# Will this change to a Trainium2 kernel pass its check?

The kernel runs 3 model parts in a row (beit, dsv2, gptneo) on the 8 cores of one Trainium2 chip. It is written with Tile and Bass and kept as a source tree under src/, which a build step joins into one file. The check builds it, runs it in the instruction-level simulator with the race detector on, and compares the outputs with a reference. The source before the change passes.

## The change

~~~diff
--- a/src/beit/attention.py
+++ b/src/beit/attention.py
@@ -18,17 +18,21 @@
         for n in tiles:
             q = slice(n // 2 * 128, n // 2 * 128 + 128)
             nc.tensor.matmul(arena.bank(SCORES[n % 4]), t.qT[own[n % 2], q], t.kT[own[n % 2], :], start=False, stop=True).then_inc(s.pe, 1)
-    def mix(_):
+    def mix(i):
+        q = slice(i * 128, (i + 1) * 128)
         for r in range(4):
             for h in range(2):
-                mm = nc.tensor.matmul(arena.banks[4][own[h], :], t.v[:, r, own[h]], t.pt[:, h, r, :], start=r == 0, stop=r == 3)
+                mm = nc.tensor.matmul(arena.banks[4][own[h], q], t.v[:, r, own[h]], t.pt[:, h, r, q], start=r == 0, stop=r == 3)
         mm.then_inc(s.pe, 1)
-    def leave(_):
-        nc.scalar.activation(t.mixT[:], arena.bank(4), ACT.Identity, bias=c.cols_a[:, bv:bv + 1], scale=1.0).then_inc(s.act, 1)
+    def leave(i):
+        q = slice(i * 128, (i + 1) * 128)
+        nc.scalar.activation(t.mixT[:, q], arena.bank(4)[:, q], ACT.Identity, bias=c.cols_a[:, bv:bv + 1], scale=1.0).then_inc(s.act, 1)
+    of_v = []
     nc.tensor.wait_ge(s.dve, at[2] - 1)
     nc.tensor.wait_ge(s.act, at[1])
     at, left = attend(nc, arena, c, s, at, [512] * 8, SCORES, 2, scores, t.p, t.small[:, 8:40], (3, 7),
-                      lambda n: t.pt[:, n % 2, :, n // 2 * 128:n // 2 * 128 + 128], (0, 2, 4, 6), {0: (8, (6, 7))}, mix, leave,
-                      None, lambda n, pe, act: values(nc, arena, t, s, n, pe, act))
+                      lambda n: t.pt[:, n % 2, :, n // 2 * 128:n // 2 * 128 + 128], (0, 2, 4, 6),
+                      {0: (5, (0, 1)), 1: (6, (2, 3)), 2: (7, (4, 5)), 3: (8, (6, 7))}, mix, leave,
+                      (5, 6), lambda n, pe, act: values(nc, arena, t, s, n, pe, act, of_v))
     return at
 
--- a/src/beit/qkv.py
+++ b/src/beit/qkv.py
@@ -31,17 +31,20 @@
     nc.scalar.wait_ge(s.dve, dve + 1)
     nc.scalar.activation(t.kT[:], arena.bank(5), ACT.Identity, bias=c.cols_a[:, bk:bk + 1], scale=1.0).then_inc(s.act, 1)
     return pe + 4, act + 1, dve + 3, pool
-def values(nc, arena, t, s, r, pe, act):
+def values(nc, arena, t, s, r, pe, act, of_v):
     if r == 0:
         load = NUMBER["beit.wv"]
         nc.tensor.wait_ge(s.ring[load % RING], 16 * (load // RING + 1))
-    if r > 3:
+    if r == 4:
+        nc.scalar.wait_ge(s.pe, of_v[0])
+        nc.scalar.copy(t.v[:, :, :], arena.bank(5).rearrange("p (r e) -> p r e", r=4)).then_inc(s.act, 1)
+        return pe, act + 1
+    if r > 4:
         return pe, act
     mm = accumulate(nc, arena.bank(5)[:, r * 128:(r + 1) * 128], ((t.hT[:, k, r * 128:(r + 1) * 128], t.wv[:, k, :]) for k in range(8)))
     if r < 3:
         return pe, act
     mm.then_inc(s.pe, 1)
-    nc.scalar.wait_ge(s.pe, pe + 1)
-    nc.scalar.copy(t.v[:, :, :], arena.bank(5).rearrange("p (r e) -> p r e", r=4)).then_inc(s.act, 1)
-    return pe + 1, act + 1
+    of_v.append(pe + 1)
+    return pe + 1, act
 
--- a/src/beit/stages.py
+++ b/src/beit/stages.py
@@ -13,8 +13,13 @@
     nc.scalar.preload_act_table_set("natural_log_exp_and_others")
     done = {}
     with k.tc.tile_critical(name="loads_in", done=done):
+        consts.load_first(nc, c, s, k.ins)
         k.load(done, "beit.x0", "beit.hank1")
+        consts.load_columns(nc, c, s, k.ins)
         k.on_sp = nc.sync.partition_id()
+        nc.sync.nop().then_inc(s.sp, 1)
+        nc.scalar.nop().then_inc(s.act, 1)
+        done.update({(s.sp, 10): [c.rows_a[:], c.rows_b[:]], (s.act, 1): [c.first[:]]})
     with k.tc.tile_critical(name="pid_dve", done={(s.dve, 1): []}):
         k.on_dve = nc.vector.partition_id()
         nc.vector.nop().then_inc(s.dve, 1)
@@ -23,19 +28,18 @@
     with k.tc.tile_critical(name="own", done=done):
         out_proj.choose(nc, c, t, s, k.on_dve)
         done[(s.dve, 2)] = [t.sel[:], c.eye[:]]
-        k.pid = nc.gpsimd.partition_id()
-        nc.gpsimd.nop().then_inc(s.pool, 1)
-        done[(s.pool, 1)] = []
 def vectors(k):
     arena, c, s, t, done = k.arena, k.c, k.s, k.b, {}
     with k.tc.tile_critical(name="beit_vec", done=done):
         at = out_proj.vectors(k.nc, arena, c, t, s)
         settle(done, s, at, [t.lsa, t.lsr, t.bls, c.cols_a, c.ones, arena.banks[3]])
 def own_rows(k):
-    t, done = k.b, {}
+    nc, s, t, done = k.nc, k.s, k.b, {}
     with k.tc.tile_critical(name="beit_own", done=done):
-        out_proj.own_rows(k.nc, k.arena, t).then_inc(k.s.pe, 1)
-        done[(k.s.pe, 1)] = [t.sel[:], t.x[:], k.arena.banks[5][:]]
+        out_proj.own_rows(nc, k.arena, t).then_inc(s.pe, 1)
+        k.pid = nc.gpsimd.partition_id()
+        nc.gpsimd.nop().then_inc(s.pool, 1)
+        done.update({(s.pe, 1): [t.sel[:], t.x[:], k.arena.banks[5][:]], (s.pool, 1): []})
 def attention(k):
     nc, tc, arena, c, s, t = k.nc, k.tc, k.arena, k.c, k.s, k.b
     done = {}
@@ -45,8 +49,6 @@
         sp = stream.own(nc, s, done, dsv2_loads.own_tiles(k.d, k.ins, k.on_sp), k.d.wkvo, sp)
         k.load(done, "beit.wo", "dsv2.grow", sp)
         warm(nc, arena, c, 5, 12)
-        consts.load_first(nc, c, s, k.ins)
-        consts.load_columns(nc, c, s, k.ins)
         at = norm_in.run(nc, arena, c, t, s)
         done.update({(s.dve, at[2] + 1): [c.cols_a[:]], (s.dve, at[2] + 3): [c.cols_b[:]]})
         at = qkv.run(nc, arena, c, t, s, at)
@@ -64,7 +66,7 @@
         done = {}
         with tc.tile_critical(name="beit_out", done=done):
             nc.sync.wait_ge(s.pe, 1)
-            k.load(done, "beit.wdn", "dsv2.wg2")
+            k.load(done, "beit.wdn", "dsv2.lift")
             warm(nc, arena, c, 6, 8)
             at = out_proj.project(nc, arena, c, t, s)
             warm(nc, arena, c, 6, 8)
@@ -81,7 +83,7 @@
         done = {}
         with tc.tile_critical(name="beit_mlp", done=done):
             nc.sync.wait_ge(s.pe, 1)
-            k.load(done, "dsv2.wg0", "dsv2.wg0")
+            k.load(done, "dsv2.wg0", "gptneo.k1")
             warm(nc, arena, c, 6, 6)
             at = mlp.up(nc, arena, c, t, s)
             done[(s.pe, at[0])] = [t.wup[:], *[x[:] for x in mlp.landing(t)]]
--- a/src/common/consts.py
+++ b/src/common/consts.py
@@ -49,7 +49,7 @@
     for group, rows, sem in (("a", c.rows_a, s.cols_a), ("b", c.rows_b, s.cols_b)):
         at = 0
         for key, n in COLUMNS[group]:
-            nc.scalar.dma_start(rows[at:at + n, :], ins[key][:].rearrange("(k p) -> k p", p=P)).then_inc(sem, 16)
+            nc.sync.dma_start(rows[at:at + n, :], ins[key][:].rearrange("(k p) -> k p", p=P)).then_inc(sem, 16)
             at += n
 def load_first(nc, c, s, ins):
     for n, key in enumerate(("beit_g_a", "beit_b_a")):
--- a/src/common/order.py
+++ b/src/common/order.py
@@ -2,9 +2,9 @@
     "beit.x0", "beit.x1", "beit.x2", "beit.x3", "beit.wq", "beit.wk", "beit.wv", "beit.hank0", "beit.hank1",
     "dsv2.wqr", "beit.wo", "beit.wup",
     "beit.bor", "beit.lsr", "dsv2.cos", "dsv2.sin", "dsv2.grow",
-    "beit.wdn", "dsv2.lift", "dsv2.wg2",
-    "dsv2.wg0",
-    "gptneo.k0", "gptneo.k1", "dsv2.wo", "dsv2.wu0", "dsv2.wu2",
+    "beit.wdn", "dsv2.lift",
+    "dsv2.wg0", "dsv2.wo", "gptneo.k0", "gptneo.k1",
+    "dsv2.wu0", "dsv2.wg2", "dsv2.wu2",
     "dsv2.wg1", "dsv2.wu1", "dsv2.sg1", "dsv2.su1", "dsv2.wd0", "dsv2.wd1", "dsv2.wd2", "dsv2.wd3",
     "gptneo.wq", "gptneo.wk", "gptneo.wv", "gptneo.v0", "gptneo.v1", "gptneo.wo",
 )
--- a/src/common/softmax.py
+++ b/src/common/softmax.py
@@ -44,8 +44,8 @@
                 pe += form((n + 1) // group + ahead - 1)
             if fill is not None:
                 pe, act = fill(n, pe, act)
-            if idle is not None:
-                warm(nc, arena, c, idle, 1)
+            if idle is not None and n >= idle[1]:
+                warm(nc, arena, c, idle[0], 1)
         for h, ready in due:
             nc.scalar.wait_ge(s.pe, ready)
             leave(h)
@@ -71,6 +71,8 @@
             if n == last:
                 for i in tiles:
                     nc.tensor.wait_ge(*evac[i])
+                if h - 1 in left:
+                    nc.tensor.wait_ge(s.act, left[h - 1])
                 mix(h)
                 pe += 1
                 due.append((h, pe))
--- a/src/dsv2/stages.py
+++ b/src/dsv2/stages.py
@@ -14,8 +14,6 @@
     with tc.collective(replica_groups=EVERY, shared_outs=[x[:] for x in (t.lat, t.mix0, t.mix1)], sems=3) as cc:
         done = {}
         with tc.tile_critical(name="dsv2_entry", done=done):
-            nc.sync.wait_ge(s.pe, 3)
-            k.load(done, "gptneo.k0", "dsv2.wu2")
             warm(nc, arena, c, 4, 8)
             at = latents.norm(nc, arena, c, t, s)
             query.piece(nc, arena, t, 0)
@@ -32,6 +30,8 @@
         beit.rows(k)
         done = {}
         with tc.tile_critical(name="dsv2_mix", done=done):
+            nc.sync.wait_ge(s.pe, 1)
+            k.load(done, "dsv2.wu0", "dsv2.wu2")
             at = lift.run(nc, arena, c, t, s, k.on_dve)
             at, first = mix.run(nc, arena, c, t, s, at)
             done[(s.act, first)] = [t.mixs0[:]]
~~~

## Review

The diff alters attend's idle test, adds a wait on left[h - 1] before mix, and passes new trigger tuples from src/beit/attention.py. This look at src/common/softmax.py asks in which order attend issues form, fill, mix and leave, and which counts it assigns to the ACT and PE increments.

~~~text
$ cat -n src/common/softmax.py | sed -n '1,80p'
1	from concourse import mybir
2	from src.common.pe import turn
3	from src.common.warm import warm
4	ALU = mybir.AluOpType
5	ACT = mybir.ActivationFunctionType
6	AX = mybir.AxisListType
7	def attend(nc, arena, c, s, at, widths, ring, group, scores, p, m, turned, dst, on_act, after, mix, leave, idle=None, fill=None):
8	    pe, act, dve, pool = at
9	    count, ahead = len(widths), len(ring) // group
10	    of_scores, of_exp, evac, left, due = {}, {}, {}, {}, []
11	    def form(g):
12	        tiles = range(g * group, min((g + 1) * group, count))
13	        scores(tiles)
14	        for i, n in enumerate(tiles):
15	            of_scores[n] = pe + i + 1
16	        return len(tiles)
17	    for g in range(ahead):
18	        pe += form(g)
19	    for n in range(-1, count + 1):
20	        if n + 1 < count:
21	            sb, pn, k = arena.bank(ring[(n + 1) % len(ring)], widths[n + 1]), p[:, (n + 1) % 3, 0:widths[n + 1]], 4 * n + 4
22	            nc.vector.wait_ge(s.pe, of_scores[n + 1])
23	            nc.vector.tensor_reduce(m[:, k:k + 1], sb, AX.X, ALU.max, negate=True).then_inc(s.dve, 1)
24	            dve += 1
25	            nc.scalar.wait_ge(s.dve, dve)
26	            nc.scalar.activation(pn, sb, ACT.Exp, bias=m[:, k:k + 1], scale=1.0, accum_out=m[:, k + 1:k + 2]).then_inc(s.act, 1)
27	            act += 1
28	            of_exp[n + 1] = act
29	        if 0 <= n < count:
30	            pn, k, w = p[:, n % 3, 0:widths[n]], 4 * n, widths[n]
31	            nc.vector.wait_ge(s.act, of_exp[n])
32	            nc.vector.reciprocal(m[:, k + 2:k + 3], m[:, k + 1:k + 2]).then_inc(s.dve, 1)
33	            nc.vector.wait_ge(s.dve, dve + 1)
34	            nc.vector.tensor_scalar(pn, pn, m[:, k + 2:k + 3], None, ALU.mult).then_inc(s.dve, 1)
35	            dve += 2
36	            nc.tensor.wait_ge(s.dve, dve)
37	            if n >= 2:
38	                nc.tensor.wait_ge(*evac[n - 2])
39	            tp = arena.bank16(turned[n % 2])
40	            turn(nc, tp, (pn[:, r * 128:(r + 1) * 128] for r in range(w // 128)), c.eye).then_inc(s.pe, 1)
41	            pe += 1
42	            of_turn = pe
43	            if (n + 1) % group == 0 and n + 1 + (ahead - 1) * group < count:
44	                pe += form((n + 1) // group + ahead - 1)
45	            if fill is not None:
46	                pe, act = fill(n, pe, act)
47	            if idle is not None:
48	                warm(nc, arena, c, idle, 1)
49	        for h, ready in due:
50	            nc.scalar.wait_ge(s.pe, ready)
51	            leave(h)
52	            act += 1
53	            left[h] = act
54	        due = []
55	        if n >= 1:
56	            w = widths[n - 1]
57	            src = arena.bank16(turned[(n - 1) % 2])[:, 0:w].rearrange("p (r t) -> p r t", t=128)
58	            if n - 1 in on_act:
59	                nc.scalar.wait_ge(s.pe, before_turn)
60	                nc.scalar.copy(dst(n - 1), src).then_inc(s.act, 1)
61	                act += 1
62	                evac[n - 1] = (s.act, act)
63	            else:
64	                nc.vector.wait_ge(s.pe, before_turn)
65	                nc.vector.tensor_copy(dst(n - 1), src).then_inc(s.dve, 1)
66	                dve += 1
67	                evac[n - 1] = (s.dve, dve)
68	        if n >= 0:
69	            before_turn = of_turn
70	        for h, (last, tiles) in after.items():
71	            if n == last:
72	                for i in tiles:
73	                    nc.tensor.wait_ge(*evac[i])
74	                mix(h)
75	                pe += 1
76	                due.append((h, pe))
77	    for h, ready in due:
78	        nc.scalar.wait_ge(s.pe, ready)
79	        leave(h)
80	        act += 1
~~~

Lines 19 to 75 gave the order: exp n + 1, fill(n), due leaves, evac n - 1, mix. Hazard A: fill(4) copies t.v after exp 5, mix(0) at n = 5 waits for evac 0 and 1. Hazard B: the other attend callers' idle. Hazard C: bank 4's column blocks. This grep asks who calls attend and values, and which lines name t.v, idle or SCORES.

~~~text
$ grep -rnE 'attend\(|values\(|\bt\.v\b|idle|\bSCORES\b' src
src/gptneo/stages.py:50:def attend(k):
src/schedule.py:44:        gptneo.attend(k)
src/common/arena.py:15:assert all(a + n <= END - BASE for a, n in REGIONS.values())
src/common/consts.py:27:    for group in COLUMNS.values():
src/common/softmax.py:7:def attend(nc, arena, c, s, at, widths, ring, group, scores, p, m, turned, dst, on_act, after, mix, leave, idle=None, fill=None):
src/common/softmax.py:47:            if idle is not None:
src/common/softmax.py:48:                warm(nc, arena, c, idle, 1)
src/beit/stages.py:54:        settle(done, s, at, [t.x, t.h, t.hT, t.stats, t.aggr, t.small, t.wq, t.wk, t.wv, t.qT, t.kT, t.v, t.p, t.pt, t.mixT, t.hank,
src/beit/attention.py:8:SCORES = (0, 1, 2, 6)
src/beit/attention.py:17:            nc.tensor.matmul(arena.bank(SCORES[n % 4]), c.flip[:], t.hank[:, n % 2, lo:lo + 512], start=True, stop=False)
src/beit/attention.py:20:            nc.tensor.matmul(arena.bank(SCORES[n % 4]), t.qT[own[n % 2], q], t.kT[own[n % 2], :], start=False, stop=True).then_inc(s.pe, 1)
src/beit/attention.py:24:                mm = nc.tensor.matmul(arena.banks[4][own[h], :], t.v[:, r, own[h]], t.pt[:, h, r, :], start=r == 0, stop=r == 3)
src/beit/attention.py:30:    at, left = attend(nc, arena, c, s, at, [512] * 8, SCORES, 2, scores, t.p, t.small[:, 8:40], (3, 7),
src/beit/attention.py:32:                      None, lambda n, pe, act: values(nc, arena, t, s, n, pe, act))
src/beit/qkv.py:34:def values(nc, arena, t, s, r, pe, act):
src/beit/qkv.py:45:    nc.scalar.copy(t.v[:, :, :], arena.bank(5).rearrange("p (r e) -> p r e", r=4)).then_inc(s.act, 1)
src/dsv2/stages.py:38:            settle(done, s, at, [t.lat, t.latv, t.lift, t.kn, t.v, t.qn, t.qr, t.p, t.pt, t.small, t.mixs1, t.hT, t.resid, t.residg,
src/dsv2/lift.py:24:        empty(nc, s, False, t.v[:, j, :], out)
src/dsv2/attention.py:24:            mm = nc.tensor.matmul(out[:, r * 128:384], t.v[:, r, h * 128:(h + 1) * 128], t.pt[:, h, r, r * 128:384],
src/dsv2/attention.py:31:    (pe, act, dve, pool), left = attend(
src/build.py:68:        self.imports = list(dict.fromkeys([m for m, _, _ in self.names.values()] + list(self.modules.values())))
src/build.py:170:    for m in LOADED.values():
~~~

The read of src/common/softmax.py showed no wait in attend that names a fill's own count. From the diff's first hunk, this look at src/beit/attention.py asks which waits scores, the callbacks and the prologue carry, and which banks SCORES names.

~~~text
$ cat -n src/beit/attention.py | sed -n '1,50p'
1	from concourse import mybir
2	from src.beit.qkv import values
3	from src.common.consts import first_column
4	from src.common.order import NUMBER
5	from src.common.sems import RING
6	from src.common.softmax import attend
7	ACT = mybir.ActivationFunctionType
8	SCORES = (0, 1, 2, 6)
9	def run(nc, arena, c, t, s, at):
10	    bv = first_column("beit_b_v")
11	    own = (slice(0, 64), slice(64, 128))
12	    for n in (NUMBER["beit.hank0"], NUMBER["beit.hank1"]):
13	        nc.tensor.wait_ge(s.ring[n % RING], 16 * (n // RING + 1))
14	    def scores(tiles):
15	        for n in tiles:
16	            lo = 384 - 128 * (n // 2)
17	            nc.tensor.matmul(arena.bank(SCORES[n % 4]), c.flip[:], t.hank[:, n % 2, lo:lo + 512], start=True, stop=False)
18	        for n in tiles:
19	            q = slice(n // 2 * 128, n // 2 * 128 + 128)
20	            nc.tensor.matmul(arena.bank(SCORES[n % 4]), t.qT[own[n % 2], q], t.kT[own[n % 2], :], start=False, stop=True).then_inc(s.pe, 1)
21	    def mix(_):
22	        for r in range(4):
23	            for h in range(2):
24	                mm = nc.tensor.matmul(arena.banks[4][own[h], :], t.v[:, r, own[h]], t.pt[:, h, r, :], start=r == 0, stop=r == 3)
25	        mm.then_inc(s.pe, 1)
26	    def leave(_):
27	        nc.scalar.activation(t.mixT[:], arena.bank(4), ACT.Identity, bias=c.cols_a[:, bv:bv + 1], scale=1.0).then_inc(s.act, 1)
28	    nc.tensor.wait_ge(s.dve, at[2] - 1)
29	    nc.tensor.wait_ge(s.act, at[1])
30	    at, left = attend(nc, arena, c, s, at, [512] * 8, SCORES, 2, scores, t.p, t.small[:, 8:40], (3, 7),
31	                      lambda n: t.pt[:, n % 2, :, n // 2 * 128:n // 2 * 128 + 128], (0, 2, 4, 6), {0: (8, (6, 7))}, mix, leave,
32	                      None, lambda n, pe, act: values(nc, arena, t, s, n, pe, act))
33	    return at
~~~

Hazard A stays: PE waits before mix(0) are dve after tensor_scalar 5 (which needs nothing of ACT past exp 5), evac 3, 0 and 1; no line seen waits for fill(4)'s copy. Hazard B: src/dsv2/attention.py:31 is the other caller. This look asks what idle and after it passes to attend.

~~~text
$ cat -n src/dsv2/attention.py | sed -n '1,60p'
1	import concourse.bass as bass
2	from concourse import mybir
3	from src.common.consts import first_column
4	from src.common.softmax import attend
5	ALU = mybir.AluOpType
6	def residual(nc, c, t, s, pid):
7	    g = first_column("dsv2_g_m")
8	    nc.vector.tensor_copy(t.resid[:].unsqueeze(1), t.hT[:, bass.ds(pid % 4, 1), 2:8, :, :]).then_inc(s.dve, 1)
9	    nc.vector.wait_ge(s.dve, 1)
10	    for m in range(2):
11	        nc.vector.tensor_scalar(t.residg[:, m, :].rearrange("p (r c) -> p r c", r=6), t.resid[:, :, m, :],
12	                                c.cols_b[:, g + m:g + m + 1], None, ALU.mult)
13	def run(nc, arena, c, t, s, at):
14	    def scores(tiles):
15	        n = tiles[0]
16	        h, i = n // 3, n % 3
17	        q, out = slice(i * 128, (i + 1) * 128), arena.bank(n % 3, 128 * (i + 1))
18	        nc.tensor.matmul(out, t.qn[:, h, q], t.kn[:, h, 0:128 * (i + 1)], start=True, stop=False)
19	        nc.tensor.matmul(out[:, q], c.eye[:], c.mask[:], start=False, stop=False)
20	        nc.tensor.matmul(out, t.qr[:, h, q], t.lat[:, 2:4 + 2 * i, 4, :], start=False, stop=True).then_inc(s.pe, 1)
21	    def mix(h):
22	        out = arena.bank(5 + h, 384)
23	        for r in range(3):
24	            mm = nc.tensor.matmul(out[:, r * 128:384], t.v[:, r, h * 128:(h + 1) * 128], t.pt[:, h, r, r * 128:384],
25	                                  start=r == 0, stop=r == 2)
26	        mm.then_inc(s.pe, 1)
27	    def leave(h):
28	        nc.scalar.copy((t.mixs0, t.mixs1)[h][:], arena.bank(5 + h, 384)).then_inc(s.act, 1)
29	    nc.tensor.wait_ge(s.act, at[1])
30	    nc.tensor.wait_ge(s.dve, at[2])
31	    (pe, act, dve, pool), left = attend(
32	        nc, arena, c, s, at, [128, 256, 384] * 2, (0, 1, 2), 1, scores, t.p, t.small[:, 4:28], (4, 7),
33	        lambda n: t.pt[:, n // 3, 0:n % 3 + 1, n % 3 * 128:n % 3 * 128 + 128], (1, 4), {0: (3, (1, 2)), 1: (6, (4, 5))}, mix, leave)
34	    return (pe, act, dve, pool), left[0]
~~~

The attention source showed scores waiting for nothing. Hazards D and E are the moved loads and partition_id instructions, many of them in src/beit/stages.py. This look asks what each critical declares and how sync is ordered there.

~~~text
$ cat -n src/beit/stages.py | sed -n '1,80p'
1	from src.beit import attention as mix
2	from src.beit import finish, loads, mlp, norm_in, out_proj, qkv
3	from src.common import consts, stream
4	from src.common.exchange import EVERY, gather, scatter
5	from src.common.sems import settle
6	from src.common.warm import warm
7	from src.dsv2 import loads as dsv2_loads
8	from src.dsv2 import start as dsv2
9	def flat(x):
10	    return x[:].rearrange("p r k c -> p r (k c)")
11	def start(k):
12	    nc, c, s, t, d = k.nc, k.c, k.s, k.b, k.d
13	    nc.scalar.preload_act_table_set("natural_log_exp_and_others")
14	    done = {}
15	    with k.tc.tile_critical(name="loads_in", done=done):
16	        k.load(done, "beit.x0", "beit.hank1")
17	        k.on_sp = nc.sync.partition_id()
18	    with k.tc.tile_critical(name="pid_dve", done={(s.dve, 1): []}):
19	        k.on_dve = nc.vector.partition_id()
20	        nc.vector.nop().then_inc(s.dve, 1)
21	    consts.build(nc, c)
22	    done = {}
23	    with k.tc.tile_critical(name="own", done=done):
24	        out_proj.choose(nc, c, t, s, k.on_dve)
25	        done[(s.dve, 2)] = [t.sel[:], c.eye[:]]
26	        k.pid = nc.gpsimd.partition_id()
27	        nc.gpsimd.nop().then_inc(s.pool, 1)
28	        done[(s.pool, 1)] = []
29	def vectors(k):
30	    arena, c, s, t, done = k.arena, k.c, k.s, k.b, {}
31	    with k.tc.tile_critical(name="beit_vec", done=done):
32	        at = out_proj.vectors(k.nc, arena, c, t, s)
33	        settle(done, s, at, [t.lsa, t.lsr, t.bls, c.cols_a, c.ones, arena.banks[3]])
34	def own_rows(k):
35	    t, done = k.b, {}
36	    with k.tc.tile_critical(name="beit_own", done=done):
37	        out_proj.own_rows(k.nc, k.arena, t).then_inc(k.s.pe, 1)
38	        done[(k.s.pe, 1)] = [t.sel[:], t.x[:], k.arena.banks[5][:]]
39	def attention(k):
40	    nc, tc, arena, c, s, t = k.nc, k.tc, k.arena, k.c, k.s, k.b
41	    done = {}
42	    with tc.tile_critical(name="beit_in", done=done):
43	        nc.sync.wait_ge(s.pe, 1)
44	        sp = k.load(done, "dsv2.wqr", "dsv2.wqr")
45	        sp = stream.own(nc, s, done, dsv2_loads.own_tiles(k.d, k.ins, k.on_sp), k.d.wkvo, sp)
46	        k.load(done, "beit.wo", "dsv2.grow", sp)
47	        warm(nc, arena, c, 5, 12)
48	        consts.load_first(nc, c, s, k.ins)
49	        consts.load_columns(nc, c, s, k.ins)
50	        at = norm_in.run(nc, arena, c, t, s)
51	        done.update({(s.dve, at[2] + 1): [c.cols_a[:]], (s.dve, at[2] + 3): [c.cols_b[:]]})
52	        at = qkv.run(nc, arena, c, t, s, at)
53	        at = mix.run(nc, arena, c, t, s, at)
54	        settle(done, s, at, [t.x, t.h, t.hT, t.stats, t.aggr, t.small, t.wq, t.wk, t.wv, t.qT, t.kT, t.v, t.p, t.pt, t.mixT, t.hank,
55	                             t.gb, c.eye, c.flip, c.ones, c.first, c.rows_a, c.rows_b, c.eps6, *arena.banks])
56	def feed_forward(k):
57	    nc, tc, arena, c, s, t = k.nc, k.tc, k.arena, k.c, k.s, k.b
58	    land = [t.mixr, *mlp.landing(t), t.yall0, t.yall1, t.yall2, t.yall3, k.d.hT, k.d.rall, k.d.wkv]
59	    with tc.collective(replica_groups=EVERY, shared_outs=[x[:] for x in land], sems=15) as cc:
60	        scatter(cc, 0, t.mixr[:], t.mixT[:], "R p (S c) -> S p R c")
61	        own_rows(k)
62	        vectors(k)
63	        dsv2.fold_query(k)
64	        done = {}
65	        with tc.tile_critical(name="beit_out", done=done):
66	            nc.sync.wait_ge(s.pe, 1)
67	            k.load(done, "beit.wdn", "dsv2.wg2")
68	            warm(nc, arena, c, 6, 8)
69	            at = out_proj.project(nc, arena, c, t, s)
70	            warm(nc, arena, c, 6, 8)
71	            at = out_proj.norm(nc, arena, c, t, s, at)
72	            done.update({(s.act, at[1] - 1): [t.hs0[:]], (s.dve, at[2] - 1): [t.hs1[:]], (s.act, at[1]): [t.hs2[:]], (s.dve, at[2]): [t.hs3[:]]})
73	            at = out_proj.turn_residual(nc, arena, c, t, s, at)
74	            settle(done, s, at, [t.mixr, t.wo, t.lsa, t.bor, t.x1, t.stats, t.aggr, t.small, t.hn, t.x1bT, t.bls, c.eye, c.eye32, c.halves, c.ones,
75	                                 c.cols_a, c.eps6, *[arena.banks[i] for i in (0, 2, 3, 4, 5, 6, 7)]])
76	        for p, (dst, src) in enumerate(zip(mlp.landing(t), (t.hs0, t.hs1, t.hs2, t.hs3))):
77	            gather(cc, (1, 2, 13, 14)[p], flat(dst), src[:].rearrange("p k c -> p (k c)"), hold=p == 3)
78	        dsv2.tables(k)
79	        dsv2.fold_own(k)
80	        gather(cc, 12, k.d.wkv[:], k.d.wkvs[:])
~~~

The read of src/beit/attention.py confirmed bank 4 for mix and mixT for leave. For hazard A, this look at src/beit/qkv.py asks whether the copy of bank 5 into t.v is ordered with anything else.

~~~text
$ cat -n src/beit/qkv.py | sed -n '1,50p'
1	from concourse import mybir
2	from src.beit import config
3	from src.beit.norm_in import ON_ACT
4	from src.common.consts import first_column, keep_columns, turn_columns
5	from src.common.order import NUMBER
6	from src.common.pe import accumulate
7	from src.common.sems import RING
8	ALU = mybir.AluOpType
9	ACT = mybir.ActivationFunctionType
10	def run(nc, arena, c, t, s, at):
11	    pe, act, dve, pool = at
12	    bq, bk = first_column("beit_b_q"), first_column("beit_b_k")
13	    for n in (NUMBER["beit.wq"], NUMBER["beit.wk"]):
14	        nc.tensor.wait_ge(s.ring[n % RING], 16 * (n // RING + 1))
15	    for k in range(8):
16	        on_act = sum(j in ON_ACT for j in range(k + 1))
17	        nc.tensor.wait_ge(s.act, act - 4 + on_act)
18	        nc.tensor.wait_ge(s.dve, dve - 4 + k + 1 - on_act)
19	        for bank, w in ((4, t.wq), (5, t.wk)):
20	            mm = nc.tensor.matmul(arena.bank(bank), w[:, k, :], t.hT[:, k, :], start=k == 0, stop=k == 7)
21	            if k == 7:
22	                mm.then_inc(s.pe, 1)
23	    turn_columns(nc, arena, c, s, "a", 7)
24	    turn_columns(nc, arena, c, s, "b", 3)
25	    nc.vector.wait_ge(s.pe, pe + 3)
26	    keep_columns(nc, arena, c, s, "a", 7)
27	    nc.vector.wait_ge(s.dve, dve + 1)
28	    nc.vector.tensor_scalar(t.qT[:], arena.bank(4), c.cols_a[:, bq:bq + 1], config.SCALE, ALU.add, ALU.mult).then_inc(s.dve, 1)
29	    nc.vector.wait_ge(s.pe, pe + 4)
30	    keep_columns(nc, arena, c, s, "b", 3)
31	    nc.scalar.wait_ge(s.dve, dve + 1)
32	    nc.scalar.activation(t.kT[:], arena.bank(5), ACT.Identity, bias=c.cols_a[:, bk:bk + 1], scale=1.0).then_inc(s.act, 1)
33	    return pe + 4, act + 1, dve + 3, pool
34	def values(nc, arena, t, s, r, pe, act):
35	    if r == 0:
36	        load = NUMBER["beit.wv"]
37	        nc.tensor.wait_ge(s.ring[load % RING], 16 * (load // RING + 1))
38	    if r > 3:
39	        return pe, act
40	    mm = accumulate(nc, arena.bank(5)[:, r * 128:(r + 1) * 128], ((t.hT[:, k, r * 128:(r + 1) * 128], t.wv[:, k, :]) for k in range(8)))
41	    if r < 3:
42	        return pe, act
43	    mm.then_inc(s.pe, 1)
44	    nc.scalar.wait_ge(s.pe, pe + 1)
45	    nc.scalar.copy(t.v[:, :, :], arena.bank(5).rearrange("p (r e) -> p r e", r=4)).then_inc(s.act, 1)
46	    return pe + 1, act + 1
~~~

The grep listed src/common/consts.py, which the diff also changes by moving the column loads to nc.sync. For hazard D, this look asks which semaphores load_first and load_columns increment, how many DMAs there are, and where their waits stand.

~~~text
$ cat -n src/common/consts.py | sed -n '1,80p'
1	from concourse import mybir
2	from src.common.arena import BF16, F32, P
3	ALU = mybir.AluOpType
4	MASKED = -(2.0 ** 100)
5	TABLE = {
6	    "const.eye": ("const", 0, [P, P], BF16),
7	    "const.flip": ("const", 256, [P, P], BF16),
8	    "const.ones": ("const", 512, [P, P], BF16),
9	    "const.mask": ("const", 768, [P, P], BF16),
10	    "const.eye32": ("const", 1024, [P, P], F32),
11	    "const.ones32": ("const", 1536, [P, P], F32),
12	    "const.halves": ("const", 10240, [P, P], F32),
13	    "const.rows_a": ("const", 2048, [P, P], BF16),
14	    "const.rows_b": ("const", 2304, [P, P], BF16),
15	    "const.cols_a": ("const", 2560, [P, 64], F32),
16	    "const.cols_b": ("const", 2816, [P, 64], F32),
17	    "const.first": ("const", 3136, [P, 2, 8], BF16),
18	    "const.eps6": ("const", 3072, [P, 1], F32),
19	    "const.eps5": ("const", 3104, [P, 1], F32),
20	}
21	COLUMNS = {
22	    "a": [("beit_b_q", 1), ("beit_b_k", 1), ("beit_b_v", 1), ("beit_g_m", 8),
23	          ("beit_b_m", 8), ("beit_b_up", 4), ("beit_b_down", 8), ("beit_ls_m", 8), ("gptneo_b_o", 16)],
24	    "b": [("dsv2_g_a", 16), ("dsv2_g_c", 4), ("dsv2_g_m", 2), ("gptneo_g_a", 16), ("gptneo_b_a", 16)],
25	}
26	def first_column(name):
27	    for group in COLUMNS.values():
28	        at = 0
29	        for key, n in group:
30	            if key == name:
31	                return at
32	            at += n
33	    raise KeyError(name)
34	def build(nc, c):
35	    g = nc.gpsimd
36	    g.memset(c.ones[:], 1.0)
37	    g.memset(c.ones32[:], 1.0)
38	    g.affine_select(c.eye[:], c.ones[:], [[-1, P]], ALU.is_equal, 0.0, base=0, channel_multiplier=1)
39	    g.affine_select(c.flip[:], c.ones[:], [[1, P]], ALU.is_equal, 0.0, base=1 - P, channel_multiplier=1)
40	    g.affine_select(c.eye32[:], c.ones32[:], [[-1, P]], ALU.is_equal, 0.0, base=0, channel_multiplier=1)
41	    g.memset(c.halves[:], 0.0)
42	    for at in (-64, 0, 64):
43	        g.affine_select(c.halves[:], c.halves[:], [[-1, P]], ALU.not_equal, 0.5, base=at, channel_multiplier=1)
44	    g.memset(c.eps6[:], 1e-6)
45	    g.memset(c.eps5[:], 1e-5)
46	    g.memset(c.mask[:], 0.0)
47	    g.affine_select(c.mask[:], c.mask[:], [[-1, P]], ALU.is_ge, MASKED, base=0, channel_multiplier=1)
48	def load_columns(nc, c, s, ins):
49	    for group, rows, sem in (("a", c.rows_a, s.cols_a), ("b", c.rows_b, s.cols_b)):
50	        at = 0
51	        for key, n in COLUMNS[group]:
52	            nc.scalar.dma_start(rows[at:at + n, :], ins[key][:].rearrange("(k p) -> k p", p=P)).then_inc(sem, 16)
53	            at += n
54	def load_first(nc, c, s, ins):
55	    for n, key in enumerate(("beit_g_a", "beit_b_a")):
56	        nc.scalar.dma_start(c.first[:, n, :], ins[key][:].rearrange("(p k) -> p k", k=8)).then_inc(s.first, 16)
57	def turn_columns(nc, arena, c, s, group, bank):
58	    n = sum(n for _, n in COLUMNS[group])
59	    rows, sem = (c.rows_a, s.cols_a) if group == "a" else (c.rows_b, s.cols_b)
60	    nc.tensor.wait_ge(sem, 16 * len(COLUMNS[group]))
61	    nc.tensor.transpose(arena.bank16(bank)[:, 0:n], rows[0:n, :], c.eye[0:n, 0:n]).then_inc(s.pe, 1)
62	def keep_columns(nc, arena, c, s, group, bank):
63	    n = sum(n for _, n in COLUMNS[group])
64	    cols = c.cols_a if group == "a" else c.cols_b
65	    nc.vector.tensor_copy(cols[:, 0:n], arena.bank16(bank)[:, 0:n]).then_inc(s.dve, 1)
~~~

Those printed lines did not show how k.load issues loads. The diff reorders src/common/order.py, so hazard E is a ring count or a slot whose order changed. This grep asks which lines name k.load, s.ring, RING, the semaphore s.sp, on_sp or k.pid, and where load and settle are defined.

~~~text
$ grep -rnE 'k\.load\(|def load|s\.ring|RING|s\.sp\b|on_sp|k\.pid|def settle' src
src/gptneo/attention.py:3:from src.common.sems import RING
src/gptneo/attention.py:29:        nc.tensor.wait_ge(s.ring[load % RING], 16 * (load // RING + 1))
src/gptneo/weights.py:3:from src.common.sems import RING
src/gptneo/weights.py:7:    nc.tensor.wait_ge(s.ring[load % RING], 16 * (load // RING + 1))
src/gptneo/out_proj.py:5:from src.common.sems import RING
src/gptneo/out_proj.py:12:    nc.tensor.wait_ge(s.ring[load % RING], 16 * (load // RING + 1))
src/gptneo/loads.py:3:def loads(t, ins):
src/gptneo/qkv.py:4:from src.common.sems import RING
src/gptneo/qkv.py:10:    nc.tensor.wait_ge(s.ring[load % RING], 16 * (load // RING + 1))
src/schedule.py:23:    def load(self, done, first, last, at=0):
src/common/stream.py:2:from src.common.sems import RING
src/common/stream.py:7:        if n >= RING:
src/common/stream.py:8:            nc.sync.wait_ge(s.ring[n % RING], 16 * (n // RING))
src/common/stream.py:9:        nc.sync.dma_start(dst, src).then_inc(s.ring[n % RING], 16)
src/common/stream.py:10:        nc.sync.nop().then_inc(s.sp, 1)
src/common/stream.py:11:        done[(s.sp, at + i + 1)] = [tensor[:]]
src/common/stream.py:16:    nc.sync.nop().then_inc(s.sp, 1)
src/common/stream.py:17:    done[(s.sp, at + 1)] = [tensor[:]]
src/common/consts.py:48:def load_columns(nc, c, s, ins):
src/common/consts.py:54:def load_first(nc, c, s, ins):
src/common/sems.py:1:RING = 24
src/common/sems.py:8:        self.ring = [tc.alloc_semaphore(f"ring{i}") for i in range(RING)]
src/common/sems.py:9:def settle(done, s, at, tensors):
src/beit/stages.py:16:        k.load(done, "beit.x0", "beit.hank1")
src/beit/stages.py:17:        k.on_sp = nc.sync.partition_id()
src/beit/stages.py:26:        k.pid = nc.gpsimd.partition_id()
src/beit/stages.py:44:        sp = k.load(done, "dsv2.wqr", "dsv2.wqr")
src/beit/stages.py:45:        sp = stream.own(nc, s, done, dsv2_loads.own_tiles(k.d, k.ins, k.on_sp), k.d.wkvo, sp)
src/beit/stages.py:46:        k.load(done, "beit.wo", "dsv2.grow", sp)
src/beit/stages.py:67:            k.load(done, "beit.wdn", "dsv2.wg2")
src/beit/stages.py:84:            k.load(done, "dsv2.wg0", "dsv2.wg0")
src/beit/norm_in.py:4:from src.common.sems import RING
src/beit/norm_in.py:12:    nc.vector.wait_ge(s.ring[load % RING], 16 * (load // RING + 1))
src/beit/mlp.py:5:from src.common.sems import RING
src/beit/mlp.py:13:    nc.tensor.wait_ge(s.ring[load % RING], 16 * (load // RING + 1))
src/beit/mlp.py:33:    nc.tensor.wait_ge(s.ring[load % RING], 16 * (load // RING + 1))
src/beit/attention.py:5:from src.common.sems import RING
src/beit/attention.py:13:        nc.tensor.wait_ge(s.ring[n % RING], 16 * (n // RING + 1))
src/beit/out_proj.py:8:from src.common.sems import RING
src/beit/out_proj.py:26:        nc.tensor.wait_ge(s.ring[load % RING], 16 * (load // RING + 1))
(61 lines in all)
~~~

Hazard B is closed: src/dsv2/attention.py:31 leaves idle at None. Hazard D: load_first and load_columns keep their semaphores, 16 per DMA. Hazard E: src/schedule.py:23 defines load. This look asks how load is defined and in which order the stages are scheduled.

~~~text
$ cat -n src/schedule.py | sed -n '1,75p'
1	from src.beit import stages as beit
2	from src.common import consts, stream
3	from src.common.arena import Arena, Names
4	from src.common.sems import Sems
5	from src.dsv2 import stages as dsv2
6	from src.dsv2 import loads as dsv2_loads
7	from src.dsv2 import plan as dsv2_plan
8	from src.beit import loads as beit_loads
9	from src.beit import plan as beit_plan
10	from src.gptneo import loads as gptneo_loads
11	from src.gptneo import plan as gptneo_plan
12	from src.gptneo import stages as gptneo
13	class Kernel:
14	    def __init__(self, tc, ins, outs):
15	        self.tc, self.nc, self.ins, self.outs = tc, tc.nc, ins, outs
16	        self.arena = Arena(tc.nc)
17	        self.c = Names(self.arena, consts.TABLE)
18	        self.s = Sems(tc)
19	        self.b = Names(self.arena, beit_plan.TABLE)
20	        self.d = Names(self.arena, dsv2_plan.TABLE)
21	        self.g = Names(self.arena, gptneo_plan.TABLE)
22	        self.loads = beit_loads.loads(self.b, ins) | dsv2_loads.loads(self.d, ins) | gptneo_loads.loads(self.g, ins)
23	    def load(self, done, first, last, at=0):
24	        return stream.issue(self.nc, self.s, self.loads, done, first, last, at)
25	    def out(self, dst, src):
26	        self.nc.sync.dma_start(dst, src)
27	def run(tc, ins, outs):
28	    k = Kernel(tc, ins, outs)
29	    beit.start(k)
30	    beit.attention(k)
31	    beit.feed_forward(k)
32	    dsv2.attention(k)
33	    dsv2.experts(k)
34	    with dsv2.sums(k) as cc:
35	        dsv2.last_tokens(k, cc)
36	        dsv2.rows(k, 0)
37	        dsv2.spread(k, cc, 0)
38	        beit.output(k)
39	        dsv2.rows(k, 1)
40	        dsv2.spread(k, cc, 1)
41	        gptneo.begin(k)
42	        credits = dsv2.sent(k, cc, 0)
43	        dsv2.spread(k, cc, 2, credits)
44	        gptneo.attend(k)
45	        dsv2.sent(k, cc, 1)
46	        gptneo.sent(k, cc)
47	        dsv2.last_sum(k, cc)
48	        gptneo.output(k)
~~~

The stage source printed beit_in and beit_out, but not the dsv2 criticals where the diff moves the last loads. This look at src/dsv2/stages.py asks which waits and counts surround the new load of dsv2.wu0 through dsv2.wu2 and which tensors are settled there.

~~~text
$ cat -n src/dsv2/stages.py | sed -n '1,60p'
1	from contextlib import contextmanager
2	from src.beit import stages as beit
3	from src.beit.finish import row_tiles as beit_rows
4	from src.common.counts import Counts, finish
5	from src.common.exchange import EVERY, credit, gather, hold, scatter
6	from src.common.sems import settle
7	from src.common.warm import warm
8	from src.dsv2 import attention as mix
9	from src.dsv2.config import HALVES
10	from src.dsv2 import down as out_sums, experts as hidden, finish as total, latents, lift, out_proj, query
11	from src.gptneo import stages as gptneo
12	def attention(k):
13	    nc, tc, arena, c, s, t = k.nc, k.tc, k.arena, k.c, k.s, k.d
14	    with tc.collective(replica_groups=EVERY, shared_outs=[x[:] for x in (t.lat, t.mix0, t.mix1)], sems=3) as cc:
15	        done = {}
16	        with tc.tile_critical(name="dsv2_entry", done=done):
17	            nc.sync.wait_ge(s.pe, 3)
18	            k.load(done, "gptneo.k0", "dsv2.wu2")
19	            warm(nc, arena, c, 4, 8)
20	            at = latents.norm(nc, arena, c, t, s)
21	            query.piece(nc, arena, t, 0)
22	            query.piece(nc, arena, t, 1)
23	            at = latents.turn(nc, arena, c, t, s, at)
24	            done[(s.dve, at[2])] = [t.lsrc[:], arena.banks[0][:], arena.banks[5][:]]
25	            query.piece(nc, arena, t, 2)
26	            at = query.roots(nc, arena, c, t, s, at)
27	            done[(s.dve, at[2])] = [arena.banks[3][:]]
28	            at = query.last_piece(nc, arena, t, s, at)
29	            settle(done, s, at, [t.wqc, t.latn, t.ktmp, t.krot, t.kcs, t.small, t.hT, t.rall, t.rq, t.qn, t.qr, t.qtab,
30	                                 c.eye, c.ones, c.ones32, c.cols_b, c.eps6, *[arena.banks[i] for i in (1, 2, 4, 7)]])
31	        gather(cc, 2, beit.flat(t.lat), t.lsrc[:].rearrange("p k c -> p (k c)"))
32	        beit.rows(k)
33	        done = {}
34	        with tc.tile_critical(name="dsv2_mix", done=done):
35	            at = lift.run(nc, arena, c, t, s, k.on_dve)
36	            at, first = mix.run(nc, arena, c, t, s, at)
37	            done[(s.act, first)] = [t.mixs0[:]]
38	            settle(done, s, at, [t.lat, t.latv, t.lift, t.kn, t.v, t.qn, t.qr, t.p, t.pt, t.small, t.mixs1, t.hT, t.resid, t.residg,
39	                                 c.eye, c.mask, c.cols_b, *arena.banks])
40	        for h, (dst, src) in enumerate(((t.mix0, t.mixs0), (t.mix1, t.mixs1))):
41	            gather(cc, h, dst[:], src[:])
42	        for h in range(2):
43	            gptneo.keys(k, h)
44	def experts(k):
45	    nc, tc, arena, c, s, t = k.nc, k.tc, k.arena, k.c, k.s, k.d
46	    with tc.collective(replica_groups=EVERY, shared_outs=[x[:] for x in (t.xg0, t.xg1, t.ssall)], sems=4) as cc:
47	        done = {}
48	        with tc.tile_critical(name="dsv2_out", done=done):
49	            warm(nc, arena, c, 3, 3)
50	            at = out_proj.run(nc, arena, c, t, s)
51	            done.update({(s.dve, 1): [t.xgs0[:]], (s.dve, 2): [t.xgs1[:]], (s.dve, 5): [t.xgs2[:]], (s.dve, 7): [t.x2T[:]]})
52	            settle(done, s, at, [t.wo, t.mix0, t.mix1, t.resid, t.residg, t.sq, t.ssrow, c.ones, c.eye, c.cols_b,
53	                                 *[arena.banks[i] for i in (0, 1, 2, 3, 4)]])
54	        for i, tokens in enumerate(HALVES):
55	            gather(cc, i, t.xg0[:, :, tokens], (t.xgs0, t.xgs1)[i][:])
56	        gather(cc, 2, t.xg1[:], t.xgs2[:])
57	        gather(cc, 3, t.ssall[:], t.ssrow[:], "R p c -> S (R p) c")
58	    done = {}
59	    with tc.tile_critical(name="dsv2_x2rows", done=done):
60	        at = total.residual_rows(nc, arena, c, t, s)
~~~

The first grep named REGIONS in src/common/arena.py, and the diff names the moved loads. For hazard F, the memory of the loads now issued earlier, this grep asks at which region offsets the tables place their tensors.

~~~text
$ grep -rnE '"(dsv2|gptneo|beit)\.(wo|k0|k1|wg[0-2]|wu[0-2]|lift|p|pt|h|hT|x|x1|wup|wdn|mixr|hs[0-3]|x1bT|hn|yall[0-3]|act|wq|wk|wv|hank|qT|kT|v|lat|wqr|rall)": ?\(' src
src/gptneo/plan.py:5:    "gptneo.wq": ("raw", 16384, [128, 16, 256], BF16),
src/gptneo/plan.py:6:    "gptneo.wk": ("attn", 0, [128, 16, 256], BF16),
src/gptneo/plan.py:7:    "gptneo.wv": ("attn", 8192, [128, 16, 256], BF16),
src/gptneo/plan.py:8:    "gptneo.wo": ("attn", 16384, [128, 2, 2048], BF16),
src/gptneo/plan.py:24:    "gptneo.p": ("up", 24704, [32, 128], BF16),
src/beit/plan.py:3:    "beit.wq": ("early", 0, [128, 8, 128], BF16),
src/beit/plan.py:4:    "beit.wk": ("early", 2048, [128, 8, 128], BF16),
src/beit/plan.py:5:    "beit.wv": ("early", 4096, [128, 8, 128], BF16),
src/beit/plan.py:6:    "beit.wo": ("early", 6144, [128, 8, 1024], BF16),
src/beit/plan.py:7:    "beit.wup": ("early", 22528, [128, 8, 512], BF16),
src/beit/plan.py:8:    "beit.wdn": ("early", 30720, [128, 4, 1024], BF16),
src/beit/plan.py:9:    "beit.hank": ("early", 38912, [128, 2, 896], BF16),
src/beit/plan.py:10:    "beit.x": ("down", 0, [128, 4, 1024], BF16),
src/beit/plan.py:11:    "beit.h": ("down", 8192, [128, 4, 1024], BF16),
src/beit/plan.py:12:    "beit.hT": ("down", 16384, [128, 8, 512], BF16),
src/beit/plan.py:13:    "beit.qT": ("down", 24576, [128, 512], BF16),
src/beit/plan.py:14:    "beit.kT": ("down", 25600, [128, 512], BF16),
src/beit/plan.py:15:    "beit.v": ("down", 26624, [128, 4, 128], BF16),
src/beit/plan.py:17:    "beit.pt": ("down", 8192, [128, 2, 4, 512], BF16),
src/beit/plan.py:18:    "beit.p": ("act", 2048, [128, 3, 512], BF16),
src/beit/plan.py:19:    "beit.x1": ("down", 16384, [128, 512], F32),
src/beit/plan.py:20:    "beit.hn": ("down", 18432, [128, 512], BF16),
src/beit/plan.py:24:    "beit.hs0": ("act", 8192, [128, 2, 64], BF16),
src/beit/plan.py:25:    "beit.hs1": ("act", 8448, [128, 2, 64], BF16),
src/beit/plan.py:26:    "beit.hs2": ("act", 8704, [128, 2, 64], BF16),
src/beit/plan.py:27:    "beit.hs3": ("act", 8960, [128, 2, 64], BF16),
src/beit/plan.py:28:    "beit.x1bT": ("act", 9216, [128, 8, 64], F32),
src/beit/plan.py:33:    "beit.yall0": ("up", 18432, [128, 8, 2, 64], BF16),
src/beit/plan.py:34:    "beit.yall1": ("up", 20480, [128, 8, 2, 64], BF16),
src/beit/plan.py:35:    "beit.yall2": ("up", 22528, [128, 8, 2, 64], BF16),
src/beit/plan.py:36:    "beit.yall3": ("up", 24576, [128, 8, 2, 64], BF16),
src/beit/plan.py:37:    "beit.mixr": ("up", 26624, [128, 8, 64], BF16),
src/dsv2/plan.py:3:    "dsv2.wqr": ("raw", 0, [128, 16, 384], BF16),
src/dsv2/plan.py:8:    "dsv2.lift": ("attn", 17408, [128, 4, 512], BF16),
src/dsv2/plan.py:9:    "dsv2.wo": ("attn", 21504, [128, 16, 256], BF16),
src/dsv2/plan.py:29:    "dsv2.hT": ("attn", 8192, [128, 4, 8, 2, 64], BF16),
src/dsv2/plan.py:30:    "dsv2.rall": ("act", 0, [1, 8, 64], F32),
src/dsv2/plan.py:32:    "dsv2.lat": ("early", 8192, [128, 8, 5, 64], BF16),
src/dsv2/plan.py:39:    "dsv2.v": ("early", 32256, [128, 3, 256], BF16),
src/dsv2/plan.py:40:    "dsv2.pt": ("early", 33792, [128, 2, 3, 384], BF16),
(46 lines in all)
~~~

Sync calls carry the loads in the order of the file, but their memory was not shown for wu0, wg2, wu2, k0 and k1. dsv2.wo is at attn 21504. For hazard F, this look at src/dsv2/plan.py asks where the moved dsv2 weights lie.

~~~text
$ cat -n src/dsv2/plan.py | sed -n '1,60p'
1	from src.common.arena import BF16, F32
2	TABLE = {
3	    "dsv2.wqr": ("raw", 0, [128, 16, 384], BF16),
4	    "dsv2.wkv": ("raw", 12288, [128, 8, 576], BF16),
5	    "dsv2.wkvo": ("raw", 21504, [128, 2, 576], BF16),
6	    "dsv2.wkvs": ("raw", 23808, [128, 576], BF16),
7	    "dsv2.wqc": ("attn", 0, [128, 8, 512], BF16),
8	    "dsv2.lift": ("attn", 17408, [128, 4, 512], BF16),
9	    "dsv2.wo": ("attn", 21504, [128, 16, 256], BF16),
10	    "dsv2.wg": ("gate", 0, [128, 16, 880], BF16),
11	    "dsv2.wu": ("up", 0, [128, 16, 880], BF16),
12	    "dsv2.wd": ("down", 0, [128, 7, 2048], BF16),
13	    "dsv2.half": ("act", 2048, [128, 3, 384], F32),
14	    "dsv2.halfo": ("act", 2048, [128, 576], F32),
15	    "dsv2.gown": ("const", 9984, [128, 2], F32),
16	    "dsv2.qtab": ("const", 3200, [128, 384], F32),
17	    "dsv2.cs": ("const", 4736, [128, 3, 128], BF16),
18	    "dsv2.kcs": ("const", 5504, [64, 128], BF16),
19	    "dsv2.cst": ("const", 7296, [128, 2, 96], BF16),
20	    "dsv2.tab": ("const", 7680, [128, 384], BF16),
21	    "dsv2.town": ("const", 8448, [128, 64], BF16),
22	    "dsv2.grow": ("const", 8960, [1, 384], BF16),
23	    "dsv2.gates": ("const", 5760, [128, 2, 384], BF16),
24	    "dsv2.lsrc": ("const", 7296, [128, 5, 64], BF16),
25	    "dsv2.latn": ("const", 7936, [64, 512], BF16),
26	    "dsv2.krot": ("const", 8960, [64, 2, 64], BF16),
27	    "dsv2.ktmp": ("const", 9216, [64, 2, 64], F32),
28	    "dsv2.small": ("const", 9728, [128, 64], F32),
29	    "dsv2.hT": ("attn", 8192, [128, 4, 8, 2, 64], BF16),
30	    "dsv2.rall": ("act", 0, [1, 8, 64], F32),
31	    "dsv2.rq": ("act", 2048, [128, 384], F32),
32	    "dsv2.lat": ("early", 8192, [128, 8, 5, 64], BF16),
33	    "dsv2.mix0": ("early", 13312, [128, 8, 384], BF16),
34	    "dsv2.mix1": ("early", 19456, [128, 8, 384], BF16),
35	    "dsv2.resid": ("early", 25600, [128, 6, 2, 64], BF16),
36	    "dsv2.qn": ("early", 27648, [128, 2, 384], BF16),
37	    "dsv2.qr": ("early", 29184, [128, 2, 384], BF16),
38	    "dsv2.kn": ("early", 30720, [128, 2, 384], BF16),
39	    "dsv2.v": ("early", 32256, [128, 3, 256], BF16),
40	    "dsv2.pt": ("early", 33792, [128, 2, 3, 384], BF16),
41	    "dsv2.p": ("early", 38400, [128, 3, 384], BF16),
42	    "dsv2.latv": ("act", 2048, [128, 4, 384], BF16),
43	    "dsv2.mixs0": ("act", 5120, [128, 384], BF16),
44	    "dsv2.mixs1": ("act", 5888, [128, 384], BF16),
45	    "dsv2.x2T": ("raw", 24576, [128, 2, 384], F32),
46	    "dsv2.residg": ("act", 6656, [128, 2, 384], BF16),
47	    "dsv2.xgs0": ("early", 35328, [128, 192], BF16),
48	    "dsv2.xgs1": ("early", 35712, [128, 192], BF16),
49	    "dsv2.xgs2": ("early", 36096, [128, 384], BF16),
50	    "dsv2.sq": ("early", 36864, [128, 2, 384], BF16),
51	    "dsv2.ssrow": ("early", 38400, [1, 384], F32),
52	    "dsv2.x2n": ("act", 5376, [128, 3, 256], F32),
53	    "dsv2.xg0": ("early", 0, [128, 8, 384], BF16),
54	    "dsv2.xg1": ("early", 6144, [128, 8, 384], BF16),
55	    "dsv2.ssall": ("early", 40960, [8, 384], F32),
56	    "dsv2.rst": ("early", 27648, [128, 384], F32),
57	    "dsv2.rstg": ("early", 29184, [128, 2, 384], F32),
58	    "dsv2.t1": ("early", 32256, [128, 2, 384], F32),
59	    "dsv2.t2": ("early", 35328, [128, 2, 384], F32),
60	    "dsv2.sil": ("early", 38400, [128, 2, 384], BF16),
~~~

src/dsv2/plan.py placed wg at gate 0 and wu at up 0, while wo starts at attn 21504; the lines read do not show all release points, so hazards D and F stay open. Hazard A is settled by src/common/softmax.py:19-75 and the diff. Does the check of the changed kernel report t.v as the raced tensor?

## Verdict

1. Change: the mix of beit attention is split into four column blocks, the first after tile 5, and the copy of bank 5 into t.v moves on ACT from fill(3) to fill(4). 2. Before: the mix stood at n = 8, waiting for evac 6, an ACT increment after the copy of t.v. 3. Now: at n = 4 ACT runs exp 5 (softmax.py:26), then the copy (line 46). At n = 5 PE waits for DVE's tensor_scalar 5, which needs nothing of ACT past exp 5 (31-36), and evac 3, on DVE (38). mix(0) waits for evac 0 and 1 (72-74), both issued earlier. left[-1] does not exist, and scores has no wait (attention.py:14-20). Evac 4, the next ACT increment PE awaits, is awaited at n = 6. So mix(0) may read t.v while ACT writes it: this should fire. 4. Later mixes follow evac 4. left[h - 1] is set at lines 49-53 before the next mix, so bank 4's column blocks add no cycle. 5. dsv2's caller leaves idle at None, so the tuple breaks nothing there. 6. Column loads keep cols_a and cols_b, 16 per DMA, awaited at consts.py:60; the s.sp count of 10 is nine loads plus one nop. 7. Open: the overlap and release of the moved loads, and pool's partition_id; these weigh less than item 3.

Forecast: data race.

## The check

~~~text
tile_stack_beit_dsv2_gptneo.py: 47 modules, 1769 lines
E   concourse.bass_interp.WorkerRaceCondition: Worker process crashed during simulation: 1 (exit code 1), 2 (exit code 1), 3 (exit code 1), 4 (exit code 1), 5 (exit code 1), 6 (exit code 1), 7 (exit code 1), 8 (exit code 1)
E   Worker 1 raised bass_rust.RaceCondition: Single-core race (core 0)
E   READ(timed_kernel/beit.v_120) without proper synchronization with prior op WRITE(timed_kernel/beit.v_120) which is Activation instruction #24, but this READ is only synchronized with Activation instructions through #23.
E   Prior Instruction I-671 : ACT TensorCopy wait:S[pe]>=21 out=[dt.bfloat16@timed_kernel/beit.v_120_set:[[512, 128], [1, 512]]] in=[dt.float32@bank5_set:[[512, 128], [1, 512]]]  update:S[act]++1 layer=timed_kernel
E   Current Instruction I-692 :  PE Matmult wait:S[dve]>=34 out=[dt.float32@bank4_set:[[512, 64], [1, 128]]] in=[dt.bfloat16@timed_kernel/beit.pt_122_set:[[4096, 128], [1, 128]], dt.bfloat16@timed_kernel/beit.v_120_set:[[512, 128], [1, 64]]] start_tensor_calc=True stop_tensor_calc=False tile_size=(128, 64) tile_position=(0, 0)  layer=timed_kernel
E   Prior WRITE AP: PhysicalAccessPattern(ap=[[512, 128], [1, 512]], offset=0, dtype=dt.bfloat16, dynamic_ap_info=None, memref='timed_kernel/beit.v_120', memsetref='timed_kernel/beit.v_120_set', shape_register=None, bass_ap=None)
E   Current READ AP: PhysicalAccessPattern(ap=[[512, 128], [1, 64]], offset=0, dtype=dt.bfloat16, dynamic_ap_info=None, memref='timed_kernel/beit.v_120', memsetref='timed_kernel/beit.v_120_set', shape_register=None, bass_ap=None)
E   Shadow view of prior WRITE:325
E   Shadow view of current READ:327
E   Prior Instruction Traceback:
E     File "test_sim_stack_beit_dsv2_gptneo.py", line 1161, in test_tile_stack_beit_dsv2_gptneo
E       _rtest()
E     File "test_sim_stack_beit_dsv2_gptneo.py", line 867, in test_tile_stack_beit_dsv2_gptneo
E       _ret = tile_stack_beit_dsv2_gptneo_kernel(tc, ins, outs)
E     File "src/main.py:6, in tile_stack_beit_dsv2_gptneo_kernel
E       schedule__run(tc, ins, outs)
E     File "src/schedule.py:30, in schedule__run
E       beit_stages__attention(k)
E     File "src/beit/stages.py:55, in beit_stages__attention
E       at = beit_attention__run(nc, arena, c, t, s, at)
E     File "src/beit/attention.py:33, in beit_attention__run
E       at, left = common_softmax__attend(nc, arena, c, s, at, [512] * 8, beit_attention__SCORES, 2, scores, t.p, t.small[:, 8:40], (3, 7),
E     File "src/common/softmax.py:46, in common_softmax__attend
E       pe, act = fill(n, pe, act)
E     File "src/beit/attention.py:36, in <lambda>
E       (5, 6), lambda n, pe, act: beit_qkv__values(nc, arena, t, s, n, pe, act, of_v))
E     File "src/beit/qkv.py:40, in beit_qkv__values
E       nc.scalar.copy(t.v[:, :, :], arena.bank(5).rearrange("p (r e) -> p r e", r=4)).then_inc(s.act, 1)
E   Current Instruction Traceback:
E     File "test_sim_stack_beit_dsv2_gptneo.py", line 1161, in test_tile_stack_beit_dsv2_gptneo
E       _rtest()
E     File "test_sim_stack_beit_dsv2_gptneo.py", line 867, in test_tile_stack_beit_dsv2_gptneo
E       _ret = tile_stack_beit_dsv2_gptneo_kernel(tc, ins, outs)
E     File "src/main.py:6, in tile_stack_beit_dsv2_gptneo_kernel
E       schedule__run(tc, ins, outs)
E     File "src/schedule.py:30, in schedule__run
E       beit_stages__attention(k)
E     File "src/beit/stages.py:55, in beit_stages__attention
E       at = beit_attention__run(nc, arena, c, t, s, at)
E     File "src/beit/attention.py:33, in beit_attention__run
...
E     File "src/beit/attention.py:25, in mix
E       mm = nc.tensor.matmul(arena.banks[4][own[h], q], t.v[:, r, own[h]], t.pt[:, h, r, q], start=r == 0, stop=r == 3)
E   caused by RuntimeError: in instruction I-692: OpDebugInfo(OpDebugInfoData { op_name: None, tensorizer_id: None, filename: Some("tile_stack_beit_dsv2_gptneo.py"), lineno: Some(384), bass_funcname: Some("beit_attention__run.<locals>.mix"), kernel_name: Some("test_tile_stack_beit_dsv2_gptneo:timed_kernel"), 
E   (The other workers' errors are in this exception's `raised`, and on stderr.)
1 failed
~~~

## Finding the cause

The check reported the race on beit.v: PE instruction I-692 in mix is ordered only through ACT #23, while the write of t.v is ACT #24. That agrees with softmax.py:19-75. The open point is whether a wait on the copy's own ACT count removes the race and whether anything else remains.

The message names the read of beit.v by the first matmul of mix (src/beit/attention.py:25), ordered only with ACT instructions through #23, against the copy into t.v in values (src/beit/qkv.py:40), which is ACT #24. The change put mix(0) at n = 5 and moved the copy from fill(3) to fill(4). ACT issues exp 5 at the top of iteration 4 and then the copy. DVE's tensor_scalar 5 needs nothing of ACT past exp 5, and PE reaches mix(0) through that DVE count, evac 3, evac 0 and evac 1, none of which follows the copy. The old mix at n = 8 awaited evac 6, an ACT increment behind the copy. The patch records the copy's ACT count in of_v and makes PE wait for it before mix(0).

~~~diff
--- a/src/beit/attention.py
+++ b/src/beit/attention.py
@@ -19,6 +19,8 @@
             q = slice(n // 2 * 128, n // 2 * 128 + 128)
             nc.tensor.matmul(arena.bank(SCORES[n % 4]), t.qT[own[n % 2], q], t.kT[own[n % 2], :], start=False, stop=True).then_inc(s.pe, 1)
     def mix(i):
+        if i == 0:
+            nc.tensor.wait_ge(s.act, of_v[1])
         q = slice(i * 128, (i + 1) * 128)
         for r in range(4):
             for h in range(2):
--- a/src/beit/qkv.py
+++ b/src/beit/qkv.py
@@ -38,6 +38,7 @@
     if r == 4:
         nc.scalar.wait_ge(s.pe, of_v[0])
         nc.scalar.copy(t.v[:, :, :], arena.bank(5).rearrange("p (r e) -> p r e", r=4)).then_inc(s.act, 1)
+        of_v.append(act + 1)
         return pe, act + 1
     if r > 4:
         return pe, act
~~~

The race on beit.v should be gone, because PE awaits the ACT count of the copy, and the copy itself waits only for PE work issued at n = 3, so no cycle arises. The check will likely pass; the moved loads and the pool's partition_id remain the places where another failure could appear.

~~~text
tile_stack_beit_dsv2_gptneo.py: 47 modules, 1772 lines
Relative error of output 0 in the simulator: 3.510e-03
Relative error of output 1 in the simulator: 5.937e-03
Relative error of output 2 in the simulator: 6.653e-03
1 passed
~~~

The fix was run again with one part left out at a time (lines of the changed kernel):
- src/beit/attention.py:22: needed; without it: E   concourse.bass_interp.WorkerRaceCondition: Worker process crashed during simulation: 1 (exit code 1), 2 (exit code 1), 3 (exit code 1), 4 (exit code 1), 5 (exit code 1), 6 (exit code 1), 7 (exit c
- src/beit/qkv.py:41: needed; without it: E   IndexError: list index out of range

## Why

In src/beit/qkv.py the change moves the ACT copy of bank 5 into t.v from fill(3) to fill(4), behind exp 5, and src/beit/attention.py sets the first mix at n = 5. At n = 5, before mix(0), PE awaits tensor_scalar 5 and evac 3, 0 and 1; none of these follows the copy. The check raised RaceCondition on beit.v: the copy is ACT #24, the matmul was synchronized through #23. With PE awaiting the copy's s.act count, the check passed; without that wait, a WorkerRaceCondition returned. No run took the two moves apart.

In these runs the kernel passed where PE, before its first beit mix, had awaited an s.act count at or past the copy into t.v, and raced where it had awaited only counts that do not follow that copy.

Read before the verdict: src/common/softmax.py:1-80, src/beit/attention.py:1-50, src/dsv2/attention.py:1-60, src/beit/stages.py:1-80, src/beit/qkv.py:1-50, src/common/consts.py:1-80, src/schedule.py:1-75, src/dsv2/stages.py:1-60, src/dsv2/plan.py:1-60.
